# Will this change to a Trainium2 kernel pass its check?

The kernel runs 3 model parts in a row (gemma1b, dsv2, olmo1) on the 8 cores of one Trainium2 chip. It is written with Tile and Bass and kept as a source tree under src/, which a build step joins into one file. The check builds it, runs it in the instruction-level simulator with the race detector on, and compares the outputs with a reference. The source before the change passes.

## The change

~~~diff
--- a/src/common/consts.py
+++ b/src/common/consts.py
@@ -18,15 +18,17 @@
     "turn32": (CONST + 1024, [128, 128], BF16),
     "turn64": (CONST + 1280, [128, 128], BF16),
     "gain": (CONST + 1536, [128, ROWS], F32),
-    "mask1": (CONST + 1920, [128, 384], BF16),
-    "mask2": (CONST + 2688, [128, 2, 256], BF16),
-    "cos2": (CONST + 3712, [128, 256], BF16),
-    "sin2": (CONST + 4224, [128, 256], BF16),
-    "pos": (CONST + 4736, [128, 4], F32),
+    "mask1": (CONST + 1920, [128, 2, 384], BF16),
+    "mask2": (CONST + 3456, [128, 2, 256], BF16),
+    "cos2": (CONST + 4480, [128, 256], BF16),
+    "sin2": (CONST + 4992, [128, 256], BF16),
+    "pos": (CONST + 5504, [128, 6], F32),
     "eps": (CONST + 7424, [128, 4], F32),
     "ones32": (CONST + 7456, [128, 1], F32),
-    "cos1": (CONST + 4768, [128, 48], BF16),
-    "sin1": (CONST + 4864, [128, 48], BF16),
+    "cos1": (CONST + 5536, [128, 48], BF16),
+    "sin1": (CONST + 5632, [128, 48], BF16),
+    "cosq": (CONST + 5728, [128, 192], BF16),
+    "sinq": (CONST + 6112, [128, 192], BF16),
     "y0t": (CONST + 6528, [128, 9, 48], BF16),
 }
 EPS = [1152 * 1e-6, 256 * 1e-6, 2048 * 1e-6, 512 * 1e-6]
--- a/src/common/setup.py
+++ b/src/common/setup.py
@@ -8,8 +8,9 @@
 TEMPS = {
     "grow": (AT, [128, 128], BF16),
     "key1": (AT + 256, [128, 8, 48], I32),
-    "late": (AT + 1792, [128, 384], F32),
+    "late": (AT + 8448, [128, 2, 384], F32),
     "own": (AT + 3328, [128, 2, 128], BF16),
+    "query": (AT + 7424, [128, 2, 2, 128], BF16),
     "turns": (AT + 3840, [128, 256], F32),
     "grow2": (AT + 4864, [128, 128], BF16),
     "key2": (AT + 5120, [128, 8, 32], I32),
@@ -30,7 +31,9 @@
     for i, name in enumerate(("cos", "sin")):
         mine = ins["gemma1b_" + name].rearrange("(j c) d -> c j d", c=8)[bass.ds(pid, 1), :, :]
         nc.sync.dma_start(t.own[:48, i, :], mine.rearrange("o j d -> (o j) d"))
-    nc.sync.dma_start(c.pos[:, 2:4], t.where[:, bass.ds(pid * 2 + 2, 2)])
+        tiles = ins["gemma1b_" + name].rearrange("(s k p) d -> s p k d", s=2, p=96)
+        nc.sync.dma_start(t.query[:96, i, :, :], tiles[bass.ds(pid % 2, 1), :, :, :].rearrange("o p k d -> (o p) k d"))
+    nc.sync.dma_start(c.pos[:, 2:6], t.where[:, bass.ds(pid * 4 + 2, 4)])
 def load_rest(nc, ins, c, t):
     nc.gpsimd.iota(t.key1[:], [[1, 8], [8, 48]], base=0, channel_multiplier=0)
     nc.gpsimd.dma_start(t.turns[:], t.tables[:, 128:384])
@@ -52,7 +55,7 @@
             dve.up(nc.vector.tensor_scalar(c.gain[:, at : at + count], got[:, at - first : at - first + count], added, factor, ALU.add, ALU.mult))
 def fill_first(nc, lanes, arena, c, t):
     b = arena.banks
-    uses = [c.eps, c.ident, c.ones, c.ident32, c.gain, c.cos1, c.sin1, t.grow, t.own, b[0], b[2]]
+    uses = [c.eps, c.ident, c.ones, c.ident32, c.gain, c.cos1, c.sin1, c.cosq, c.sinq, t.grow, t.own, t.query, b[0], b[2]]
     with lanes.section("setup", uses) as s:
         pe, act, dve = s.pe, s.act, s.dve
         nc.vector.memset(c.ones[:], 1.0)
@@ -63,21 +66,27 @@
         rows = pe.up(nc.tensor.transpose(half(b[0])[:, 0:LATER], t.grow[:LATER, :], c.ident[:LATER, :LATER]))
         for i in range(2):
             last = nc.tensor.transpose(half(b[2])[:, 64 * i : 64 * i + 48], t.own[:48, i, :], c.ident[:48, :48])
+            for k in range(2):
+                at = 128 + 192 * i + 96 * k
+                last = nc.tensor.transpose(half(b[2])[:, at : at + 96], t.query[:96, i, k, :], c.ident[:96, :96])
         own = pe.up(last)
         nc.scalar.wait_ge(pe.sem, own)
         nc.scalar.copy(c.cos1[:], half(b[2])[:, 0:48])
-        act.up(nc.scalar.copy(c.sin1[:], half(b[2])[:, 64:112]))
+        nc.scalar.copy(c.sin1[:], half(b[2])[:, 64:112])
+        nc.scalar.copy(c.cosq[:], half(b[2])[:, 128:320])
+        act.up(nc.scalar.copy(c.sinq[:], half(b[2])[:, 320:512]))
         nc.vector.wait_ge(pe.sem, rows)
         gains(nc, dve, c, half(b[0]), 0, LATER)
 def mask(nc, lanes, c, t):
     with lanes.section("setup.mask", [c.mask1, c.pos, t.key1, t.late]) as s:
         dve = s.dve
         key = t.key1[:].rearrange("p c j -> p (c j)")
-        late = dve.up(nc.vector.tensor_scalar(t.late[:], key, c.pos[:, 2:3], None, ALU.is_gt))
-        nc.vector.wait_ge(dve.sem, late)
-        out = dve.up(nc.vector.scalar_tensor_tensor(t.late[:], key, c.pos[:, 3:4], t.late[:], ALU.is_le, ALU.add))
-        nc.vector.wait_ge(dve.sem, out)
-        dve.up(nc.vector.tensor_scalar(c.mask1[:], t.late[:], FAR, None, ALU.mult))
+        for g in range(2):
+            late = dve.up(nc.vector.tensor_scalar(t.late[:, g, :], key, c.pos[:, 2 + 2 * g : 3 + 2 * g], None, ALU.is_gt))
+            nc.vector.wait_ge(dve.sem, late)
+            out = dve.up(nc.vector.scalar_tensor_tensor(t.late[:, g, :], key, c.pos[:, 3 + 2 * g : 4 + 2 * g], t.late[:, g, :], ALU.is_le, ALU.add))
+            nc.vector.wait_ge(dve.sem, out)
+            dve.up(nc.vector.tensor_scalar(c.mask1[:, g, :], t.late[:, g, :], FAR, None, ALU.mult))
 def fill_rest(nc, lanes, arena, c, t):
     b = arena.banks
     uses = [c.ident, c.ones32, c.turn32, c.turn64, c.gain, c.mask2, c.cos2, c.sin2, c.pos, t.turns, t.grow2, t.key2, t.cs2, t.cs2r, b[1], b[3]]
--- a/src/common/tables.py
+++ b/src/common/tables.py
@@ -13,6 +13,8 @@
     p = np.arange(128)
     cols = [8 * (p % 32) + p // 32 + 4 * tile for tile in range(2)]
     for c in range(8):
-        cols += [8 * (p % 48) + c, 8 * (p % 48) + c - 256]
+        for g in range(2):
+            at = 192 * (c % 2) + 8 * (p % 24) + 4 * g + p // 24
+            cols += [at, at - 256]
     return np.stack(cols, axis=1).astype(np.float32)
 
--- a/src/gemma1b/attn_out.py
+++ b/src/gemma1b/attn_out.py
@@ -1,17 +1,25 @@
 from src.common.consts import ALU, GELU, gain
 from src.common import norms
-from src.gemma1b.config import OWN, TILES
+from src.gemma1b.config import HEADS, OWN, TILES, TURN
 def run(env, m):
     nc, lanes, c, b = env.nc, env.lanes, env.c, env.banks
-    uses = [m.sq, m.xg, m.rs, m.t, m.xt, m.x1, m.h2, c.ones, c.gain, c.eps, b[6], b[7], b[5]]
+    uses = [m.ysums, c.ident, m.sq, m.xg, m.rs, m.t, m.xt, m.x1, m.h2, c.ones, c.gain, c.eps, b[6], b[7], b[5]]
     with lanes.section("gemma.attn_out", uses) as s:
         pe, act, dve = s.pe, s.act, s.dve
-        y = b[6][:, : OWN * TILES].rearrange("p (n t) -> p n t", n=TILES)
-        sq = act.up(norms.squares(nc, m.sq[:], y))
+        for i in range(2):
+            for h in range(HEADS):
+                at = TURN * TILES * i
+                last = nc.tensor.matmul(b[6][:, at : at + TURN * TILES], c.ident[:, :], m.ysums[:, 2 * h + i, :, :], start=h == 0, stop=h == HEADS - 1)
+        full = pe.up(last)
+        y = b[6][:, : OWN * TILES].rearrange("p (s n t) -> p n s t", s=2, n=TILES)
+        halves = lambda ap: ap.rearrange("p n (s t) -> p n s t", s=2)
+        nc.scalar.wait_ge(pe.sem, full)
+        sq = act.up(norms.squares(nc, halves(m.sq[:]), y))
         nc.tensor.wait_ge(act.sem, sq)
         total = pe.up(norms.total(nc, c.ones, b[7][:, :OWN], lambda k: m.sq[:, k, :], TILES))
         nc.vector.wait_ge(act.sem, sq)
-        yg = dve.up(nc.vector.tensor_tensor(m.xg[:], y, norms.over_tokens(gain(c, "gemma1b_g_a2"), OWN), ALU.mult))
+        gains = gain(c, "gemma1b_g_a2").unsqueeze(2).unsqueeze(3).to_broadcast([128, TILES, 2, TURN])
+        yg = dve.up(nc.vector.tensor_tensor(halves(m.xg[:]), y, gains, ALU.mult))
         root = norms.root(nc, s, m.rs[:], b[7][:, :OWN], c.eps[:, 0:1], (pe, total))
         nc.vector.wait_ge(act.sem, root)
         nc.vector.wait_ge(dve.sem, yg)
--- a/src/gemma1b/config.py
+++ b/src/gemma1b/config.py
@@ -4,5 +4,6 @@
 FIRST = 32
 HIDDEN = 864
 HIDDEN_TILES = [(m * 128, min(128, HIDDEN - m * 128)) for m in range(7)]
-EPS = 1e-6
+TURN = 24
+QUERIES = 8 * TURN
 
--- a/src/gemma1b/entry.py
+++ b/src/gemma1b/entry.py
@@ -2,12 +2,12 @@
 from src.common import norms
 from src.common.arena import half
 from src.common.consts import ALU, gain
-from src.gemma1b.config import OWN, TILES
+from src.gemma1b.config import OWN, TILES, TURN
 def load(nc, ins, m, pid):
     nc.sync.dma_start(m.xo[:OWN, :], ins["gemma1b_x"].rearrange("(j c) d -> c j d", c=8)[bass.ds(pid, 1), :, :].rearrange("o j d -> (o j) d"))
 def run(env, m):
     nc, lanes, c, b = env.nc, env.lanes, env.c, env.banks
-    with lanes.section("gemma.entry", [m.xo, m.xt, m.sq, m.xg, m.rs, m.ho, c.ident, c.ones, c.gain, c.eps, b[6], b[7]]) as s:
+    with lanes.section("gemma.entry", [m.xo, m.xt, m.sq, m.xg, m.rs, m.hmine, c.ident, c.ones, c.gain, c.eps, b[6], b[7]]) as s:
         pe, act, dve = s.pe, s.act, s.dve
         for k in range(TILES):
             last = nc.tensor.transpose(half(b[6])[:, 48 * k : 48 * k + 48], m.xo[:OWN, 128 * k : 128 * k + 128], c.ident[:OWN, :OWN])
@@ -23,5 +23,10 @@
         root = norms.root(nc, s, m.rs[:], b[7][:, :OWN], c.eps[:, 0:1], (pe, total))
         nc.vector.wait_ge(act.sem, root)
         nc.vector.wait_ge(dve.sem, xg)
-        dve.up(nc.vector.tensor_tensor(m.ho[:], m.xg[:], norms.over_tiles(m.rs[:], TILES), ALU.mult))
+        halves = lambda ap: ap.rearrange("p n (s t) -> p s n t", s=2)
+        for i in range(2):
+            got = dve.up(nc.vector.tensor_tensor(m.hmine[:, i, :, :], halves(m.xg[:])[:, i, :, :], norms.over_tiles(m.rs[:, TURN * i : TURN * i + TURN], TILES), ALU.mult))
+        nc.vector.wait_ge(dve.sem, got)
+        copies = m.hmine[:, 0:2, :, :].rearrange("p s n t -> p (s n t)").unsqueeze(1).to_broadcast([128, 3, 432])
+        dve.up(nc.vector.tensor_copy(m.hmine[:, 2:8, :, :].rearrange("p (r s) n t -> p r (s n t)", r=3), copies))
 
--- a/src/gemma1b/keys.py
+++ b/src/gemma1b/keys.py
@@ -3,17 +3,17 @@
 from src.gemma1b.config import OWN, TILES
 def run(env, m):
     nc, lanes, c, b = env.nc, env.lanes, env.c, env.banks
-    uses = [m.ho, m.wk, m.wv, m.kprod, m.ksq, m.krs, m.kvo, c.ones, c.gain, c.eps, c.cos1, c.sin1, *b[:4]]
+    uses = [m.hmine, m.wk, m.wv, m.kprod, m.ksq, m.krs, m.kvo, c.ones, c.gain, c.eps, c.cos1, c.sin1, *b[:4]]
     with lanes.section("gemma.keys", uses) as s:
         pe, act, dve = s.pe, s.act, s.dve
         ready = []
         for part in range(2):
             for k in range(TILES):
-                last = nc.tensor.matmul(b[part][:, :OWN], m.wk[:, k, 128 * part : 128 * part + 128], m.ho[:, k, :], start=k == 0, stop=k == TILES - 1)
+                last = nc.tensor.matmul(b[part][:, :OWN], m.wk[:, k, 128 * part : 128 * part + 128], m.hmine[:, 0:2, k, :], start=k == 0, stop=k == TILES - 1)
             ready.append(pe.up(last))
         for part in range(2):
             for k in range(TILES):
-                last = nc.tensor.matmul(b[2][:, OWN * part : OWN * part + OWN], m.wv[:, k, 128 * part : 128 * part + 128], m.ho[:, k, :], start=k == 0, stop=k == TILES - 1)
+                last = nc.tensor.matmul(b[2][:, OWN * part : OWN * part + OWN], m.wv[:, k, 128 * part : 128 * part + 128], m.hmine[:, 0:2, k, :], start=k == 0, stop=k == TILES - 1)
         values = pe.up(last)
         lo, hi = b[0][:, :OWN], b[1][:, :OWN]
         prod = lambda i: m.kprod[:, i, :]
--- a/src/gemma1b/layer.py
+++ b/src/gemma1b/layer.py
@@ -1,17 +1,14 @@
-from src.common.stream import columns
 from src.gemma1b.config import HIDDEN_TILES
 def rows(env, name):
     return env.ins["gemma1b_" + name].rearrange("(k p) n -> p k n", p=128)
 def attention_loads(env, m):
-    wq = rows(env, "w_q")
-    singles = [(m.wk, rows(env, "w_k")), (m.wv, rows(env, "w_v")), (m.wq0, wq[:, :, 0:512]), (m.wq1, wq[:, :, 512:1024]), (m.wo, rows(env, "w_o"))]
-    return [[load] for load in singles]
+    return [[(w, rows(env, name))] for w, name in ((m.wk, "w_k"), (m.wv, "w_v"), (m.wq, "w_q"), (m.wo, "w_o"))]
 def lift_loads(env, m):
-    return [columns(m.gate, rows(env, "w_gate"), 3), columns(m.up, rows(env, "w_up"), 3)]
+    return [[(m.gate, rows(env, "w_gate"))], [(m.up, rows(env, "w_up"))]]
 def lower_loads(env, m):
     down = env.ins["gemma1b_w_down"]
     full = len(HIDDEN_TILES) - 1
     tail = HIDDEN_TILES[-1][1]
     body = down[: 128 * full, :].rearrange("(k p) n -> p k n", p=128)
-    return [[*columns(m.down, body, 4, m.down[:, :full, :]), (m.down, down[128 * full :, :], m.down[:tail, full, :])]]
+    return [[(m.down, body, m.down[:, :full, :]), (m.down, down[128 * full :, :], m.down[:tail, full, :])]]
 
--- a/src/gemma1b/mix.py
+++ b/src/gemma1b/mix.py
@@ -1,23 +1,19 @@
-from src.gemma1b.config import HEADS, OWN, TILES
+from src.common import ffn
+from src.gemma1b.config import QUERIES as Q, TILES
 def run(env, m):
-    nc, lanes, c, b = env.nc, env.lanes, env.c, env.banks
-    uses = [m.v, m.pt, m.mix, m.wo, b[4], b[5], b[6]]
-    with lanes.section("gemma.mix", uses) as s:
-        pe, act, dve = s.pe, s.act, s.dve
+    nc, b = env.nc, env.banks
+    with env.lanes.section("gemma.mix", [m.v, m.pt, m.mix, m.wo, m.yhead, b[0], b[1], b[3], *b[4:8]]) as s:
+        ready = []
         for part in range(2):
             for i in range(3):
-                last = nc.tensor.matmul(b[4 + part][:, :192], m.v[:, i, 128 * part : 128 * part + 128], m.pt[:, i, :], start=i == 0, stop=i == 2)
-            pe.up(last)
-        mix = m.mix[:].rearrange("p (h part) t -> p part h t", part=2)
-        views = [b[4 + part][:, :192].rearrange("p (h t) -> p h t", h=HEADS) for part in range(2)]
-        nc.scalar.wait_ge(pe.sem, 1)
-        act.up(nc.scalar.copy(mix[:, 0, :, :], views[0]))
-        nc.vector.wait_ge(pe.sem, 2)
-        dve.up(nc.vector.tensor_copy(mix[:, 1, :, :], views[1]))
-        nc.tensor.wait_ge(act.sem, 1)
-        nc.tensor.wait_ge(dve.sem, 1)
-        for n in range(TILES):
-            for k in range(2 * HEADS):
-                last = nc.tensor.matmul(b[6][:, OWN * n : OWN * n + OWN], m.wo[:, k, 128 * n : 128 * n + 128], m.mix[:, k, :], start=k == 0, stop=k == 2 * HEADS - 1)
-        pe.up(last)
+                last = nc.tensor.matmul(b[part][:, :Q], m.v[:, i, 128 * part : 128 * part + 128], m.pt[:, i, :], start=i == 0, stop=i == 2)
+            full = s.pe.up(last)
+            nc.vector.wait_ge(s.pe.sem, full)
+            ready.append(s.dve.up(nc.vector.tensor_copy(m.mix[:, part, :], b[part][:, :Q])))
+        ffn.lower(
+            nc, s, b[3:8], range(TILES), 2,
+            lambda n, k: m.wo[:, k, 128 * n : 128 * n + 128],
+            lambda k: m.mix[:, k, :], ready,
+            lambda n: m.yhead[:, :, n, :], Q, lambda bank: bank.rearrange("p (c t) -> p c t", c=8),
+        )
 
--- a/src/gemma1b/plan.py
+++ b/src/gemma1b/plan.py
@@ -2,9 +2,8 @@
 TABLE = {
     "wk": (W, [128, 9, 256], BF16),
     "wv": (W + 4608, [128, 9, 256], BF16),
-    "wq0": (W + 9216, [128, 9, 512], BF16),
-    "wq1": (W + 18432, [128, 9, 512], BF16),
-    "wo": (W + 27648, [128, 8, 1152], BF16),
+    "wq": (W + 9216, [128, 9, 256], BF16),
+    "wo": (W + 13824, [128, 2, 1152], BF16),
     "gate": (W + 46080, [128, 9, 864], BF16),
     "up": (W + 61632, [128, 9, 864], BF16),
     "down": (W + 77184, [128, 7, 1152], BF16),
@@ -13,14 +12,15 @@
     "sq": (A + 4032, [128, 9, 48], BF16),
     "xg": (A + 4896, [128, 9, 48], F32),
     "rs": (A + 49600, [128, 48], F32),
-    "ho": (A + 6624, [128, 9, 48], BF16),
-    "kprod": (A + 7488, [128, 4, 48], F32),
-    "ksq": (A + 8256, [128, 2, 48], BF16),
-    "krs": (A + 8448, [128, 48], F32),
-    "kvo": (A + 8640, [128, 4, 48], BF16),
-    "kvall": (A + 9024, [128, 8, 4, 48], BF16),
-    "vt": (A + 12096, [128, 2, 384], BF16),
-    "v": (A + 13632, [128, 3, 256], BF16),
+    "kprod": (A + 6624, [128, 4, 48], F32),
+    "ksq": (A + 7392, [128, 2, 48], BF16),
+    "krs": (A + 7584, [128, 48], F32),
+    "kvo": (A + 7776, [128, 4, 48], BF16),
+    "kvall": (A + 8160, [128, 8, 4, 48], BF16),
+    "hmine": (A + 11232, [128, 8, 9, 24], BF16),
+    "hq": (A + 39712, [128, 8, 9, 24], BF16),
+    "vt": (A + 47008, [128, 2, 384], BF16),
+    "v": (A + 43168, [128, 3, 256], BF16),
     "qprod": (A + 15168, [128, 4, 192], F32),
     "qsq": (A + 18240, [128, 2, 192], BF16),
     "qrs": (A + 19008, [128, 192], F32),
@@ -30,7 +30,9 @@
     "pn": (A + 26688, [128, 2, 384], BF16),
     "pt": (A + 28224, [128, 3, 192], BF16),
     "st": (A + 29376, [128, 16], F32),
-    "mix": (A + 29440, [128, 8, 48], BF16),
+    "mix": (A + 29440, [128, 2, 192], BF16),
+    "yhead": (A + 15168, [128, 8, 9, 24], BF16),
+    "ysums": (A + 20544, [128, 8, 9, 24], BF16),
     "t": (A + 30208, [128, 9, 48], F32),
     "h2": (A + 31936, [128, 9, 48], BF16),
     "x1": (A + 45280, [128, 9, 48], F32),
--- a/src/gemma1b/queries.py
+++ b/src/gemma1b/queries.py
@@ -1,23 +1,20 @@
 from src.common.consts import gain
 from src.common import heads
-from src.gemma1b.config import HEADS, OWN, TILES
+from src.gemma1b.config import QUERIES as Q, TILES
 def run(env, m):
     nc, lanes, c, b = env.nc, env.lanes, env.c, env.banks
-    uses = [m.ho, m.wq0, m.wq1, m.qprod, m.qsq, m.qrs, m.qt, c.ones, c.gain, c.eps, c.cos1, c.sin1, b[5], b[6], b[7]]
+    uses = [m.hq, m.wq, m.qprod, m.qsq, m.qrs, m.qt, c.ones, c.gain, c.eps, c.cosq, c.sinq, b[5], b[6], b[7]]
     with lanes.section("gemma.queries", uses) as s:
         ready = []
         for part in range(2):
-            for h in range(HEADS):
-                w = (m.wq0, m.wq1)[h // 2]
-                at = 256 * (h % 2) + 128 * part
-                for k in range(TILES):
-                    last = nc.tensor.matmul(b[5 + part][:, OWN * h : OWN * h + OWN], w[:, k, at : at + 128], m.ho[:, k, :], start=k == 0, stop=k == TILES - 1)
+            for k in range(TILES):
+                last = nc.tensor.matmul(b[5 + part][:, :Q], m.wq[:, k, 128 * part : 128 * part + 128], m.hq[:, :, k, :], start=k == 0, stop=k == TILES - 1)
             ready.append(s.pe.up(last))
-        lo, hi = b[5][:, :192], b[6][:, :192]
-        view = lambda ap: ap.rearrange("p (h t) -> p h t", h=HEADS)
-        every = lambda ap: ap.unsqueeze(1).to_broadcast([128, HEADS, OWN])
+        lo, hi = b[5][:, :Q], b[6][:, :Q]
+        view = lambda ap: ap.rearrange("p (c t) -> p c t", c=8)
+        order = lambda ap: ap.rearrange("p (t c) -> p c t", c=8)
         counts = heads.squares(nc, s, m.qsq, lo, hi, ready)
-        turned = heads.turn(nc, s, view(lo), view(hi), gain(c, "gemma1b_g_qn"), every(c.cos1[:]), every(c.sin1[:]), lambda i: view(m.qprod[:, i, :]), counts)
-        total = heads.totals(nc, s, c.ones, b[7][:, :192], m.qsq, counts)
-        heads.finish(nc, s, m.qt, lambda i: m.qprod[:, i, :], m.qrs[:], b[7][:, :192], total, turned, c.eps[:, 1:2])
+        turned = heads.turn(nc, s, view(lo), view(hi), gain(c, "gemma1b_g_qn"), order(c.cosq[:]), order(c.sinq[:]), lambda i: view(m.qprod[:, i, :]), counts)
+        total = heads.totals(nc, s, c.ones, b[7][:, :Q], m.qsq, counts)
+        heads.finish(nc, s, m.qt, lambda i: m.qprod[:, i, :], m.qrs[:], b[7][:, :Q], total, turned, c.eps[:, 1:2])
 
--- a/src/gemma1b/scores.py
+++ b/src/gemma1b/scores.py
@@ -16,7 +16,7 @@
         done = []
         for g in range(2):
             st = m.st[:ROWS, 4 * g : 4 * g + 4]
-            done.append(softmax.rows(nc, s, b[g][:ROWS, :384], c.mask1[:ROWS, :], m.sm[:ROWS, g, :], m.p[:ROWS, g, :], m.pn[:ROWS, g, :], st, ready[g]))
+            done.append(softmax.rows(nc, s, b[g][:ROWS, :384], c.mask1[:ROWS, g, :], m.sm[:ROWS, g, :], m.p[:ROWS, g, :], m.pn[:ROWS, g, :], st, ready[g]))
         nc.tensor.wait_ge(dve.sem, packed)
         for i in range(3):
             for part in range(2):
--- a/src/main.py
+++ b/src/main.py
@@ -3,7 +3,9 @@
 ALL = ("core_a", "core_b", "hbm")
 def input_shard_spec():
     columns, rows = (None, ALL), (ALL, None)
+    heads = ("core_a", "core_b")
     return {
+        "gemma1b_w_q": (None, heads), "gemma1b_w_o": (heads, None),
         "gemma1b_w_gate": columns, "gemma1b_w_up": columns, "gemma1b_w_down": rows,
         "dsv2_w_q": columns, "dsv2_w_lift": columns, "dsv2_w_o": rows,
         "dsv2_w_gate": columns, "dsv2_w_up": columns, "dsv2_w_down": rows,
--- a/src/schedule.py
+++ b/src/schedule.py
@@ -73,15 +73,17 @@
     nc.scalar.preload_act_table_set(LOG_EXP)
     setup.fill_first(nc, env.lanes, env.arena, env.c, t)
     g_entry.run(env, g)
-    with Round(tc, [g.kvall[:], g.hall[:]]) as r:
+    with Round(tc, [g.hq[:], g.kvall[:], g.ysums[:], g.hall[:]]) as r:
+        r.scatter(0, g.hmine[:])
         g_keys.run(env, g)
-        r.gather(0, g.kvo[:])
+        r.gather(1, g.kvo[:])
         g_queries.run(env, g)
         setup.mask(nc, env.lanes, env.c, t)
         g_scores.run(env, g)
         g_mix.run(env, g)
+        r.scatter(2, g.yhead[:])
         g_attn_out.run(env, g)
-        r.gather(1, g.h2[:])
+        r.gather(3, g.h2[:])
         setup.fill_rest(nc, env.lanes, env.arena, env.c, t)
 def dsv2_attention(env, d, g):
     nc, tc = env.nc, env.tc
~~~

## Review

The diff moves or adds many offsets in src/gemma1b/plan.py, and its hunks leave out the lines between qrs and pn. Which byte ranges do the unchanged entries of that table hold, and do the moved and added ones now lie on a tile of another entry?

~~~text
$ cat -n src/gemma1b/plan.py | sed -n '1,60p'
1	from src.common.arena import BF16, F32, WEIGHT as W, WORK as A
2	TABLE = {
3	    "wk": (W, [128, 9, 256], BF16),
4	    "wv": (W + 4608, [128, 9, 256], BF16),
5	    "wq0": (W + 9216, [128, 9, 512], BF16),
6	    "wq1": (W + 18432, [128, 9, 512], BF16),
7	    "wo": (W + 27648, [128, 8, 1152], BF16),
8	    "gate": (W + 46080, [128, 9, 864], BF16),
9	    "up": (W + 61632, [128, 9, 864], BF16),
10	    "down": (W + 77184, [128, 7, 1152], BF16),
11	    "xo": (A, [128, 1152], BF16),
12	    "xt": (A + 2304, [128, 9, 48], F32),
13	    "sq": (A + 4032, [128, 9, 48], BF16),
14	    "xg": (A + 4896, [128, 9, 48], F32),
15	    "rs": (A + 49600, [128, 48], F32),
16	    "ho": (A + 6624, [128, 9, 48], BF16),
17	    "kprod": (A + 7488, [128, 4, 48], F32),
18	    "ksq": (A + 8256, [128, 2, 48], BF16),
19	    "krs": (A + 8448, [128, 48], F32),
20	    "kvo": (A + 8640, [128, 4, 48], BF16),
21	    "kvall": (A + 9024, [128, 8, 4, 48], BF16),
22	    "vt": (A + 12096, [128, 2, 384], BF16),
23	    "v": (A + 13632, [128, 3, 256], BF16),
24	    "qprod": (A + 15168, [128, 4, 192], F32),
25	    "qsq": (A + 18240, [128, 2, 192], BF16),
26	    "qrs": (A + 19008, [128, 192], F32),
27	    "qt": (A + 19776, [128, 2, 192], BF16),
28	    "sm": (A + 20544, [128, 2, 384], F32),
29	    "p": (A + 23616, [128, 2, 384], F32),
30	    "pn": (A + 26688, [128, 2, 384], BF16),
31	    "pt": (A + 28224, [128, 3, 192], BF16),
32	    "st": (A + 29376, [128, 16], F32),
33	    "mix": (A + 29440, [128, 8, 48], BF16),
34	    "t": (A + 30208, [128, 9, 48], F32),
35	    "h2": (A + 31936, [128, 9, 48], BF16),
36	    "x1": (A + 45280, [128, 9, 48], F32),
37	    "hall": (A + 32800, [128, 8, 9, 48], BF16),
38	    "act": (A, [128, 3, 256], F32),
39	    "hida": (A + 3072, [128, 7, 256], BF16),
40	    "hidb": (A + 39712, [128, 7, 128], BF16),
41	    "parta": (A + 6912, [128, 8, 9, 32], BF16),
42	    "partb": (A + 41504, [128, 8, 9, 16], BF16),
43	    "sumsa": (A + 20544, [128, 8, 9, 32], BF16),
44	    "sumsb": (A + 49792, [128, 8, 9, 16], BF16),
45	    "fold": (A + 11520, [128, 9, 32], F32),
46	    "fsq": (A + 12672, [128, 9, 32], BF16),
47	    "nat": (A + 47008, [128, 1152], BF16),
48	}
~~~

The table answers part: with the diff's offsets yhead (15168 to 18624) lies on qprod and qsq, and ysums (20544 to 24000) on sm and p; hq (39712 to 43168) shares bytes with hidb and partb. Peers fill hq and ysums through Round. Where are Round and scatter defined, and which files use them?

~~~text
$ grep -rnE 'Round|scatter\(|gather\(|\bAT\b|AT =' src
src/olmo1/output.py:2:from src.common.exchange import Round
src/olmo1/output.py:20:    with Round(tc, [m.yall[:SEQS, :, :]]) as r:
src/olmo1/output.py:21:        r.gather(0, m.y[:SEQS, :], "R p f -> S p R f")
src/gemma1b/ffn.py:5:AT = [at for at, _ in HIDDEN_TILES]
src/gemma1b/ffn.py:10:        lambda i, k: m.gate[:, k, AT[i] : AT[i] + ROWS[i]],
src/gemma1b/ffn.py:11:        lambda i, k: m.up[:, k, AT[i] : AT[i] + ROWS[i]],
src/schedule.py:35:from src.common.exchange import Round, on_rank0
src/schedule.py:51:        with Round(tc, [d.sums[:], d.hall2[:]]) as r:
src/schedule.py:52:            r.scatter(0, d.part[:])
src/schedule.py:56:            r.gather(1, d.h[:])
src/schedule.py:76:    with Round(tc, [g.kvall[:], g.hall[:]]) as r:
src/schedule.py:78:        r.gather(0, g.kvo[:])
src/schedule.py:84:        r.gather(1, g.h2[:])
src/schedule.py:88:    with Round(tc, [g.sumsa[:], d.hall[:], d.latall[:], g.sumsb[:]]) as r:
src/schedule.py:89:        r.scatter(0, g.parta[:])
src/schedule.py:96:        r.gather(1, d.h[:])
src/schedule.py:98:        r.gather(2, d.lat[:])
src/schedule.py:103:        r.scatter(3, g.partb[:])
src/schedule.py:112:    with Round(tc, [d.sumsa[:], o.hall[:], o.mixall[:], d.sumsb[:]]) as r:
src/schedule.py:113:        r.scatter(0, d.parta[:])
src/schedule.py:119:        r.gather(1, o.h[:])
src/schedule.py:127:        r.gather(2, o.mix[:])
src/schedule.py:129:        r.scatter(3, d.partb[:])
src/common/setup.py:7:AT = WEIGHT + 136320
src/common/setup.py:9:    "grow": (AT, [128, 128], BF16),
src/common/setup.py:10:    "key1": (AT + 256, [128, 8, 48], I32),
src/common/setup.py:11:    "late": (AT + 1792, [128, 384], F32),
src/common/setup.py:12:    "own": (AT + 3328, [128, 2, 128], BF16),
src/common/setup.py:13:    "turns": (AT + 3840, [128, 256], F32),
src/common/setup.py:14:    "grow2": (AT + 4864, [128, 128], BF16),
src/common/setup.py:15:    "key2": (AT + 5120, [128, 8, 32], I32),
src/common/setup.py:16:    "cs2": (AT + 6144, [128, 2, 2, 32], BF16),
src/common/setup.py:17:    "cs2r": (AT + 6400, [128, 2, 2, 4, 32], BF16),
src/common/exchange.py:4:class Round:
src/common/exchange.py:16:    def gather(self, i, mine, pattern="R p n t -> S p R n t"):
src/common/exchange.py:18:    def scatter(self, i, mine, pattern="R p S n t -> S p R n t"):
~~~

Round and its scatter and gather stand in src/common/exchange.py from line 4, and src/schedule.py uses two to four exchanges inside one Round. What does a scatter move from rank R to rank S, and what makes a peer hold back a write into hq or ysums until the receiver has opened that tile?

~~~text
$ cat -n src/common/exchange.py | sed -n '1,60p'
1	from concourse import mybir
2	from concourse.libnrt import get_dma_mask_from_physical, logical_to_physical_core_id, PhysicalAddress
3	CHIP = [list(range(8))]
4	class Round:
5	    def __init__(self, tc, into):
6	        self.tc, self.into = tc, into
7	    def __enter__(self):
8	        self.ctx = self.tc.collective(replica_groups=CHIP, shared_outs=self.into, sems=len(self.into))
9	        self.cc = self.ctx.__enter__()
10	        return self
11	    def __exit__(self, *exc):
12	        return self.ctx.__exit__(*exc)
13	    def _send(self, i, mine, **how):
14	        count = self.cc.remote_dma_broadcast_einops(self.into[i], mine, remote_sem=self.cc.sems[i], **how)
15	        self.cc.wait_inc(self.cc.sems[i], count, acquire=[self.into[i]])
16	    def gather(self, i, mine, pattern="R p n t -> S p R n t"):
17	        self._send(i, mine, repeat=pattern)
18	    def scatter(self, i, mine, pattern="R p S n t -> S p R n t"):
19	        self._send(i, mine, rearrange=pattern)
20	def _route(arm, rank):
21	    phys = logical_to_physical_core_id(arm.logical - arm.logical % 8 + rank, arm.node_id_4)
22	    to = PhysicalAddress.from_phys(phys, node_id=arm.node_id_4)
23	    return to.pnc, to.rid, get_dma_mask_from_physical(int(arm) % 128, phys)
24	def to_rank0(tc, every, mine):
25	    nc = tc.nc
26	    nc.sync.dma_start(every[0], mine)
27	    with tc.collective(replica_groups=CHIP, shared_outs=[every[:]], sems=1, stream="rows") as cc:
28	        (arrived,) = cc.sems
29	        for arm in tc.SwitchCoreId(engines=[mybir.EngineType.Pool], n=128):
30	            rank = arm.logical % 8
31	            if rank:
32	                pid, rid, mask = _route(arm, 0)
33	                cc.remote_dma(every[rank], mine, remote_sem=arrived, pid=pid, routing_id=rid, dma_engine_mask=mask)
34	            else:
35	                cc.wait_entry_barrier(synchronizes=[every[:]])
36	                phys = [logical_to_physical_core_id(arm.logical + r, arm.node_id_4) for r in range(8)]
37	                total = sum(get_dma_mask_from_physical(p, phys[0]).bit_count() for p in phys[1:])
38	                cc.wait_inc(arrived, total, acquire=[every[:]])
39	def on_rank0(tc, body):
40	    for arm in tc.SwitchCoreId(engines=[mybir.EngineType.SP], n=128):
41	        if arm.logical % 8 == 0:
42	            body()
~~~

The grep placed the changed Round at src/schedule.py line 76 and further Rounds at lines 51, 88 and 112. In what order do the loads, setup parts, sections and exchanges run from line 36 on, and where do the tiles of src/gemma1b/plan.py get made?

~~~text
$ cat -n src/schedule.py | sed -n '1,80p'
1	import src.dsv2.attn_out as d_attn_out
2	import src.dsv2.entry as d_entry
3	import src.dsv2.ffn as d_ffn
4	import src.dsv2.fold as d_fold
5	import src.dsv2.keys as d_keys
6	import src.dsv2.latent as d_latent
7	import src.dsv2.layer as d_layer
8	import src.dsv2.mix as d_mix
9	import src.dsv2.output as d_output
10	import src.dsv2.plan as d_plan
11	import src.dsv2.queries as d_queries
12	import src.dsv2.scores as d_scores
13	import src.gemma1b.attn_out as g_attn_out
14	import src.gemma1b.entry as g_entry
15	import src.gemma1b.ffn as g_ffn
16	import src.gemma1b.fold as g_fold
17	import src.gemma1b.keys as g_keys
18	import src.gemma1b.layer as g_layer
19	import src.gemma1b.mix as g_mix
20	import src.gemma1b.output as g_output
21	import src.gemma1b.plan as g_plan
22	import src.gemma1b.queries as g_queries
23	import src.gemma1b.scores as g_scores
24	import src.olmo1.cache as o_cache
25	import src.olmo1.entry as o_entry
26	import src.olmo1.layer as o_layer
27	import src.olmo1.mix as o_mix
28	import src.olmo1.output as o_output
29	import src.olmo1.plan as o_plan
30	import src.olmo1.scores as o_scores
31	import src.olmo1.token as o_token
32	from src.common import setup
33	from src.common.consts import GELU, LOG_EXP, SILU
34	from src.common.env import Env
35	from src.common.exchange import Round, on_rank0
36	def run(tc, ins, outs, stack):
37	    nc = tc.nc
38	    env = Env(tc, ins, stack)
39	    g = env.arena.lay("gemma", g_plan.TABLE)
40	    d = env.arena.lay("dsv2", d_plan.TABLE)
41	    o = env.arena.lay("olmo", o_plan.TABLE)
42	    t = setup.place(nc, env.arena)
43	    with tc.manual_schedule():
44	        gemma_attention(env, g, t)
45	        env.stream.run(g_layer.lower_loads(env, g))
46	        env.stream.run(d_layer.attention_loads(env, d))
47	        g_ffn.first(env, g)
48	        d_ffn.prepare(env, d)
49	        env.stream.run(d_layer.lift_loads(env, d))
50	        dsv2_attention(env, d, g)
51	        with Round(tc, [d.sums[:], d.hall2[:]]) as r:
52	            r.scatter(0, d.part[:])
53	            env.stream.run(o_layer.loads(env, o))
54	            g_fold.run(env, g, second=True)
55	            d_attn_out.run(env, d)
56	            r.gather(1, d.h[:])
57	            o_cache.run(env, o)
58	        store0 = g_output.run(env, g, outs[0])
59	        d_ffn.first(env, d)
60	        y1, store1 = tail(env, d, o, outs)
61	        o_output.clear(env, o)
62	        on_rank0(tc, lambda: (store0(), o_output.residual(env, o, y1), store1()))
63	        o_output.finish(env, o, outs[2])
64	def gemma_attention(env, g, t):
65	    nc, tc = env.nc, env.tc
66	    setup.load_first(nc, env.ins, env.c, t)
67	    setup.load_rest(nc, env.ins, env.c, t)
68	    pid = nc.sync.partition_id()
69	    g_entry.load(nc, env.ins, g, pid)
70	    setup.load_own(nc, env.ins, env.c, t, pid)
71	    env.stream.run(g_layer.attention_loads(env, g))
72	    env.stream.run(g_layer.lift_loads(env, g))
73	    nc.scalar.preload_act_table_set(LOG_EXP)
74	    setup.fill_first(nc, env.lanes, env.arena, env.c, t)
75	    g_entry.run(env, g)
76	    with Round(tc, [g.kvall[:], g.hall[:]]) as r:
77	        g_keys.run(env, g)
78	        r.gather(0, g.kvo[:])
79	        g_queries.run(env, g)
80	        setup.mask(nc, env.lanes, env.c, t)
~~~

exchange.py lines 7 to 19 show one collective per Round over the whole list of tiles, one semaphore per exchange, a wait after each send; the send shows no receiver check of its own. In lib, where are shared_outs and the entry barrier handled, and when is that barrier signalled relative to tiles such as ysums?

~~~text
$ grep -rnE 'shared_outs|entry_barrier|def remote_dma_broadcast_einops|def wait_inc' lib/concourse
(library or docs, not printed)
~~~

The grep pointed to lib/concourse/tile.py, with remote_dma_broadcast_einops from line 952 and an entry barrier wait made once near 938 and 994. What does the send in a Round wait for, and does the second or third send of one collective wait for the receivers again?

~~~text
$ cat -n lib/concourse/tile.py | sed -n '685,764p'
(library or docs, not printed)
~~~

Lines 685 to 764 show a barrier attached per basic block and an acquire that makes this core's later accesses of the named buffers, among other instructions, wait for the arrivals. Does the remote_dma_broadcast_einops of lib/concourse/tile.py (from line 952) wait for the receivers once per collective, or again before the send into ysums?

~~~text
$ cat -n lib/concourse/tile.py | sed -n '926,1000p'
(library or docs, not printed)
~~~

The docstring at lines 968 to 976 answers: the barrier wait rides on the collective's first operation of a basic block, so the later ysums send gets no second one. Open from the diff: ysums on sm and p, late moved to AT + 8448, sections ordering acquires, bank reuse in ffn.lower. Where are sm, p, WORK, WEIGHT, section and lower set or used?

~~~text
$ grep -rnE 'm\.sm\b|m\.p\b|^(WORK|WEIGHT|CONST|WORK_END)\b|, WORK|def section|def lower|def rows|def lay|def place|def run\(self|class (Lanes|Arena|Stream|Lane|Section|Env)|def up\(' src
src/olmo1/plan.py:1:from src.common.arena import BF16, F32, WEIGHT as W, WORK as A
src/olmo1/scores.py:7:    uses = [m.k, m.qr, m.s, m.st, m.p, m.pn, m.pt, m.new, c.ident, c.ident32, b[0], b[1], b[2], b[3], b[4]]
src/olmo1/scores.py:25:        act.up(nc.scalar.activation(m.p[:PAIRS, :], b[1][:PAIRS, :128], ACT.Exp, bias=st(2), scale=SCALE, accum_out=st(3)))
src/olmo1/scores.py:32:        a = dve.up(nc.vector.tensor_scalar(m.pn[:PAIRS, :], m.p[:PAIRS, :], st(6), None, ALU.mult))
src/gemma1b/layer.py:3:def rows(env, name):
src/gemma1b/layer.py:11:def lower_loads(env, m):
src/gemma1b/plan.py:1:from src.common.arena import BF16, F32, WEIGHT as W, WORK as A
src/gemma1b/ffn.py:32:def lower_piece(env, m, first, last):
src/gemma1b/scores.py:7:    uses = [m.qt, m.kvall, m.vt, m.v, m.sm, m.p, m.pn, m.pt, m.st, c.mask1, c.ident, *b[:5]]
src/gemma1b/scores.py:19:            done.append(softmax.rows(nc, s, b[g][:ROWS, :384], c.mask1[:ROWS, :], m.sm[:ROWS, g, :], m.p[:ROWS, g, :], m.pn[:ROWS, g, :], st, ready[g]))
src/common/arena.py:4:CONST, WORK, WEIGHT, END = 0, 8192, 62272, 212800
src/common/arena.py:5:class Arena:
src/common/arena.py:12:    def lay(self, prefix, table):
src/common/stream.py:1:class Stream:
src/common/stream.py:13:    def run(self, batches):
src/common/order.py:5:    def up(self, ins):
src/common/order.py:9:class Section:
src/common/order.py:29:class Lanes:
src/common/order.py:34:    def section(self, name, uses):
src/common/setup.py:19:def place(nc, arena):
src/common/leave.py:2:def rows(nc, s, banks, ident, src, tokens, tiles, out, first=()):
src/common/env.py:5:class Env:
src/common/ffn.py:20:def lower(nc, s, banks, outs, depth, down, hidden, ready, out, columns, view):
src/common/softmax.py:3:def rows(nc, s, bank, mask, masked, p, normed, st, ready, scale=1.0):
src/dsv2/layer.py:2:def rows(env, name):
src/dsv2/layer.py:18:def lower_loads(env, m):
src/dsv2/plan.py:1:from src.common.arena import BF16, F32, WEIGHT as W, WORK as A
src/dsv2/ffn.py:37:def lower_piece(env, m, first, last):
src/dsv2/scores.py:5:    with lanes.section("dsv2.scores", [m.q, m.kn, m.kr, m.sm, m.p, m.pn, m.pt, m.st, c.mask2, c.ident, *b[:6]]) as s:
src/dsv2/scores.py:14:            done = softmax.rows(nc, s, b[i][:, :256], c.mask2[:, i % 2, :], m.sm[:, i, :], m.p[:, i, :], m.pn[:, i, :], m.st[:, 4 * i : 4 * i + 4], full[i])
src/build.py:181:    def place(name):
~~~

Scores line 19 hands sm and p to softmax.rows at src/common/softmax.py line 3; arena.py line 4 gives WORK 8192, WEIGHT 62272, END 212800, so late ends at 62272 + 136320 + 8448 + 3072 = 210112, below END. Which engines write and read sm and p there, and is anything ordered with other cores?

~~~text
$ cat -n src/common/softmax.py | sed -n '1,30p'
1	from src.common.consts import ACT, ALU
2	LOW = -3.0e38
3	def rows(nc, s, bank, mask, masked, p, normed, st, ready, scale=1.0):
4	    act, dve = s.act, s.dve
5	    nc.vector.wait_ge(s.pe.sem, ready)
6	    top = dve.up(nc.vector.tensor_tensor_reduce(masked, bank, mask, 1.0, LOW, ALU.add, ALU.max, st[:, 0:1]))
7	    nc.vector.wait_ge(dve.sem, top)
8	    top = dve.up(nc.vector.tensor_scalar(st[:, 1:2], st[:, 0:1], -scale, None, ALU.mult))
9	    nc.scalar.wait_ge(dve.sem, top)
10	    got = act.up(nc.scalar.activation(p, masked, ACT.Exp, bias=st[:, 1:2], scale=scale, accum_out=st[:, 2:3]))
11	    nc.vector.wait_ge(act.sem, got)
12	    inv = dve.up(nc.vector.reciprocal(st[:, 3:4], st[:, 2:3]))
13	    nc.vector.wait_ge(dve.sem, inv)
14	    return dve.up(nc.vector.tensor_scalar(normed, p, st[:, 3:4], None, ALU.mult))
~~~

Softmax lines 5 to 14 answer: VectorE writes sm at line 6, ScalarE reads sm and writes p at line 10, VectorE reads p at line 14, and the waits name the section's pe, act and dve alone. From src/common/order.py lines 9 to 34: what does a section wait for from its uses, and does it reach a peer's write?

~~~text
$ cat -n src/common/order.py | sed -n '1,60p'
1	ENGINES = ("pe", "act", "dve", "pool")
2	class Line:
3	    def __init__(self, sem):
4	        self.sem, self.n = sem, 0
5	    def up(self, ins):
6	        ins.then_inc(self.sem, 1)
7	        self.n += 1
8	        return self.n
9	class Section:
10	    def __init__(self, tc, name, sems, uses):
11	        self.tc, self.name, self.uses, self.done = tc, name, list(uses), {}
12	        self.lines = {e: Line(sems[e]) for e in ENGINES}
13	        self.early = set()
14	    def __enter__(self):
15	        self.pe, self.act, self.dve, self.pool = (self.lines[e] for e in ENGINES)
16	        self.ctx = self.tc.tile_critical(name=self.name, done=self.done)
17	        self.ctx.__enter__()
18	        return self
19	    def free(self, line, count, *tensors):
20	        self.done.setdefault((line.sem, count), []).extend(t[:] for t in tensors)
21	        self.early |= {id(t) for t in tensors}
22	    def __exit__(self, *exc):
23	        if exc[0] is None:
24	            last = [t[:] for t in self.uses if id(t) not in self.early]
25	            for line in self.lines.values():
26	                if line.n:
27	                    self.done.setdefault((line.sem, line.n), []).extend(last)
28	        return self.ctx.__exit__(*exc)
29	class Lanes:
30	    RING = 4
31	    def __init__(self, tc):
32	        self.tc, self.turn = tc, 0
33	        self.sets = [{e: tc.alloc_semaphore(f"lane_{e}{i}") for e in ENGINES} for i in range(self.RING)]
34	    def section(self, name, uses):
35	        sems = self.sets[self.turn % self.RING]
36	        self.turn += 1
37	        return Section(self.tc, name, sems, uses)
~~~

Section lines 16 to 27 answer: uses are released at the section's own counts through tile_critical, and those lines name no peer. The diff's mix now calls ffn.lower (src/common/ffn.py line 20) with five banks, depth 2 and ready as VectorE counts. Which line does lower wait on, and does a bank or yhead write there lose its wait?

~~~text
$ cat -n src/common/ffn.py | sed -n '1,60p'
1	from src.common.consts import ALU
2	def lift(nc, s, banks, tiles, depth, gate, up, moving, act_fn, act, hidden, columns):
3	    pe, sc, dve = s.pe, s.act, s.dve
4	    ring, counts = len(banks), []
5	    for i, (m, rows) in enumerate(tiles):
6	        bank = banks[i % ring]
7	        if i >= ring:
8	            nc.tensor.wait_ge(dve.sem, counts[i - ring])
9	        for at, w in ((0, gate), (256, up)):
10	            for k in range(depth):
11	                last = nc.tensor.matmul(bank[: w(m, k).shape[-1], at : at + columns], w(m, k), moving(k), start=k == 0, stop=k == depth - 1)
12	        full = pe.up(last)
13	        nc.scalar.wait_ge(pe.sem, full)
14	        if i >= ring:
15	            nc.scalar.wait_ge(dve.sem, counts[i - ring])
16	        lit = sc.up(nc.scalar.activation(act(i % ring)[:rows, :columns], bank[:rows, :columns], act_fn))
17	        nc.vector.wait_ge(sc.sem, lit)
18	        counts.append(dve.up(nc.vector.tensor_tensor(hidden(m), act(i % ring)[:rows, :columns], bank[:rows, 256 : 256 + columns], ALU.mult)))
19	    return counts
20	def lower(nc, s, banks, outs, depth, down, hidden, ready, out, columns, view):
21	    pe, sc, dve = s.pe, s.act, s.dve
22	    ring, freed = len(banks), []
23	    for i, n in enumerate(outs):
24	        bank = banks[i % ring]
25	        if i >= ring:
26	            line, count = freed[i - ring]
27	            nc.tensor.wait_ge(line.sem, count)
28	        for k in range(depth):
29	            if i == 0 and ready:
30	                nc.tensor.wait_ge(dve.sem, ready[k])
31	            last = nc.tensor.matmul(bank[:, :columns], down(n, k), hidden(k), start=k == 0, stop=k == depth - 1)
32	        full = pe.up(last)
33	        if i % 2:
34	            nc.vector.wait_ge(pe.sem, full)
35	            freed.append((dve, dve.up(nc.vector.tensor_copy(out(n), view(bank[:, :columns])))))
36	        else:
37	            nc.scalar.wait_ge(pe.sem, full)
38	            freed.append((sc, sc.up(nc.scalar.copy(out(n), view(bank[:, :columns])))))
39	def fold(nc, pe, ident, bank, parts, columns):
40	    for r in range(8):
41	        last = nc.tensor.matmul(bank[:, :columns], ident[:, :], parts(r), start=r == 0, stop=r == 7)
42	    return pe.up(last)
~~~

Lines 20 to 38 close lower: PE waits at line 30 on VectorE for both mix parts, and bank reuse waits on freed at line 27. Open: when a core signals that ysums may be written. In lib/concourse/tile.py, which lines say what the entry's ready signal waits for, and whether it covers accesses traced after the collective opens?

~~~text
$ grep -rnE '[Rr]eady signal|earlier accesses|peers may write|entry barrier|may write|overlap.*shared|synchronizes=.*shared_outs' lib/concourse/tile.py
(library or docs, not printed)
~~~

The lines show a ready signal on the Pool queue that peers' transfers wait for (605 to 622, 1712), but not whether it covers accesses traced after the opening; that it precedes scores stays likely. Softmax waits only locally, and ysums lies on sm and p. Does the check report unordered access to those bytes? Bank loans among sections and Tile's handling of raw overlaps were not read.

## Verdict

1. The change puts hq, kvall, ysums and hall into one Round. ysums starts at A + 20544 and spans 8*9*24*2 = 3456 bytes, to A + 24000. sm holds 20544 to 23616, and p starts at 23616 (plan.py 28-29), so peers write over both.
2. Before, the Round received into kvall and hall, at 9024 to 12096 and 32800 to 39712, clear of sm and p.
3. tile.py 968-976: the entry barrier wait rides on the collective's first operation of a basic block. That is now the hmine send; the yhead send gets no second wait. The ready signal likely precedes scores, which are traced after the Round opens.
4. softmax.py 5-14 writes sm and p and reads them behind local pe, act and dve waits. A peer's yhead send needs this core's hmine and kvo, both sent before its scores, and nothing later. A fast peer can thus write ysums while a slow core still uses sm or p. exchange.py 15 makes later local accesses of the acquired tile wait for the arrivals, and scores is traced before the ysums one. The race detector should fire.
5. Closed: lower waits at ffn.py 27 and 30, 33-38; late ends at 210112, below END 212800 (arena.py 4). yhead over qprod and qsq is local; its order rests on sections (order.py 16-27), likely sound.
6. Open: Tile's treatment of overlapping tiles, and whether the head and half order matches the ranks. The race weighs most.

Forecast: data race.

## The check

~~~text
tile_stack_gemma1b_dsv2_olmo1.py: 49 modules, 1451 lines
E   concourse.bass_interp.WorkerRaceCondition: Worker process crashed during simulation: 1 (exit code 1), 2 (exit code 1), 3 (exit code 1), 4 (exit code 1), 5 (exit code 1), 6 (exit code 1), 7 (exit code 1), 8 (exit code 1)
E   Worker 1 raised bass_rust.RaceCondition: Multi-core race on timed_kernel/gemma_ysums_144: prior op issued by core 0, current op issued by core 6 (detected on core 0)
E   WRITE(timed_kernel/gemma_ysums_144) without proper synchronization with prior op READ(timed_kernel/gemma_sm_137) which is core 0 Activation instruction #25, but this WRITE is only synchronized with core 0 Activation instructions through #19.
E   Prior Instruction I-535 : ACT Activation wait:S[lane_dve1]>=12 out=[dt.float32@timed_kernel/gemma_p_138_set+384:[[768, 96], [1, 384]], dt.float32@timed_kernel/gemma_st_141_set+6:[[16, 96], [1, 1]]] in=[dt.float32@timed_kernel/gemma_sm_137_set+384:[[768, 96], [1, 384]], dt.float32@timed_kernel/gemma_st_141_set+5:[[16, 96], [1, 1]], 1, 0] func=ActivationFunctionType.Exp  update:S[lane_act1]++1 layer=timed_kernel
E   Current Instruction I-621 :  PL RemoteDMABroadcastHostgenTriggerAnt wait:S[DMAHOSTGEN1_88]>=16 out=[dt.bfloat16@timed_kernel/gemma_ysums_144_set:[[1728, 128], [1, 1728]]] in=[dt.bfloat16@timed_kernel/gemma_yhead_143_set:[[1728, 128], [1, 1728]]] contiguous_bytes=432 remote_sem=127 remote_sem_name=collective_2_88 local_sem_update=SyncUpdate(sync_type='semaphore', id=153, ant_name='DMAHOSTGEN3_88', update_mode='sem-add-imm', update_value=16, update_reg=None) src_stride_d=432 src_stride_i=262144 src_stride_j=0 dst_stride_s=432 dst_stride_i=262144 dst_stride_j=0 dim_i=128 dim_j=1 dst_shared=False cce=0 cce_dtype=0 replica_group_size=8 port_peer_only=False  layer=timed_kernel
E   Prior READ AP: PhysicalAccessPattern(ap=[[768, 96], [1, 384]], offset=384, dtype=dt.float32, dynamic_ap_info=None, memref='timed_kernel/gemma_sm_137', memsetref='timed_kernel/gemma_sm_137_set', shape_register=None, bass_ap=None)
E   Current WRITE AP: PhysicalAccessPattern(ap=[[1728, 128], [1, 216]], offset=1296, dtype=dt.bfloat16, dynamic_ap_info=None, memref='timed_kernel/gemma_ysums_144', memsetref='timed_kernel/gemma_ysums_144_set', shape_register=None, bass_ap=None)
E   Shadow view of prior READ:309
E   Shadow view of current WRITE:379
E   Prior Instruction Traceback:
E     File "test_sim_stack_gemma1b_dsv2_olmo1.py", line 1161, in test_tile_stack_gemma1b_dsv2_olmo1
E       _rtest()
E     File "test_sim_stack_gemma1b_dsv2_olmo1.py", line 867, in test_tile_stack_gemma1b_dsv2_olmo1
E       _ret = tile_stack_gemma1b_dsv2_olmo1_kernel(tc, ins, outs)
E     File "src/main.py:17, in tile_stack_gemma1b_dsv2_olmo1_kernel
E       schedule__run(tc, {name: ap for name, ap in ins.items()}, outs, stack)
E     File "src/schedule.py:44, in schedule__run
E       schedule__gemma_attention(env, g, t)
E     File "src/schedule.py:82, in schedule__gemma_attention
E       gemma1b_scores__run(env, g)
E     File "src/gemma1b/scores.py:19, in gemma1b_scores__run
E       done.append(common_softmax__rows(nc, s, b[g][:gemma1b_scores__ROWS, :384], c.mask1[:gemma1b_scores__ROWS, g, :], m.sm[:gemma1b_scores__ROWS, g, :], m.p[:gemma1b_scores__ROWS, g, :], m.pn[:gemma1b_scores__ROWS, g, :], st, ready[g]))
E     File "src/common/softmax.py:10, in common_softmax__rows
E       got = act.up(nc.scalar.activation(p, masked, common_consts__ACT.Exp, bias=st[:, 1:2], scale=scale, accum_out=st[:, 2:3]))
E   Current Instruction Traceback:
E     File "test_sim_stack_gemma1b_dsv2_olmo1.py", line 1161, in test_tile_stack_gemma1b_dsv2_olmo1
E       _rtest()
E     File "test_sim_stack_gemma1b_dsv2_olmo1.py", line 867, in test_tile_stack_gemma1b_dsv2_olmo1
E       _ret = tile_stack_gemma1b_dsv2_olmo1_kernel(tc, ins, outs)
E     File "src/main.py:17, in tile_stack_gemma1b_dsv2_olmo1_kernel
E       schedule__run(tc, {name: ap for name, ap in ins.items()}, outs, stack)
E     File "src/schedule.py:44, in schedule__run
E       schedule__gemma_attention(env, g, t)
E     File "src/schedule.py:84, in schedule__gemma_attention
E       r.scatter(2, g.yhead[:])
E     File "src/common/exchange.py:19, in scatter
E       self._send(i, mine, rearrange=pattern)
E     File "src/common/exchange.py:14, in _send
E       count = self.cc.remote_dma_broadcast_einops(self.into[i], mine, remote_sem=self.cc.sems[i], **how)
E     File "concourse/tile.py", line 989, in remote_dma_broadcast_einops
E     File "concourse/bass.py", line 830, in remote_dma_broadcast_einops
E   (The other workers' errors are in this exception's `raised`, and on stderr.)
1 failed
~~~

## Finding the cause

The message answers: core 6's yhead send (I-621, schedule.py:84) writes ysums while core 0's ScalarE exponential (I-535, softmax.py:10) reads sm, as step 4 of the verdict expected. By the diff's table the bytes from A + 49792 carry sumsb alone. Which tiles of the three plans lie at A + 40000 and beyond?

~~~text
$ grep -rnE '\(A \+ [45][0-9]{4},' src
src/olmo1/plan.py:29:    "mixall": (A + 52256, [128, 8, 2, 48], BF16),
src/gemma1b/plan.py:14:    "rs": (A + 49600, [128, 48], F32),
src/gemma1b/plan.py:22:    "vt": (A + 47008, [128, 2, 384], BF16),
src/gemma1b/plan.py:23:    "v": (A + 43168, [128, 3, 256], BF16),
src/gemma1b/plan.py:38:    "x1": (A + 45280, [128, 9, 48], F32),
src/gemma1b/plan.py:44:    "partb": (A + 41504, [128, 8, 9, 16], BF16),
src/gemma1b/plan.py:46:    "sumsb": (A + 49792, [128, 8, 9, 16], BF16),
src/gemma1b/plan.py:49:    "nat": (A + 47008, [128, 1152], BF16),
src/dsv2/plan.py:27:    "t": (A + 47008, [128, 2, 256], F32),
src/dsv2/plan.py:29:    "st": (A + 53888, [128, 16], F32),
src/dsv2/plan.py:43:    "sumsb": (A + 44576, [128, 8, 16, 26], BF16),
src/dsv2/plan.py:44:    "y1t": (A + 51232, [128, 16, 32], BF16),
~~~

That grep lists the upper tiles of each plan; the diff showed the first Round, and line 88 of the old src/schedule.py opened the next with sumsb among its tiles. Which sections and exchanges stand between the ysums read in attn_out and the opening of that next Round, and which tiles does it open to peers?

~~~text
$ cat -n src/schedule.py | sed -n '64,116p'
64	def gemma_attention(env, g, t):
65	    nc, tc = env.nc, env.tc
66	    setup.load_first(nc, env.ins, env.c, t)
67	    setup.load_rest(nc, env.ins, env.c, t)
68	    pid = nc.sync.partition_id()
69	    g_entry.load(nc, env.ins, g, pid)
70	    setup.load_own(nc, env.ins, env.c, t, pid)
71	    env.stream.run(g_layer.attention_loads(env, g))
72	    env.stream.run(g_layer.lift_loads(env, g))
73	    nc.scalar.preload_act_table_set(LOG_EXP)
74	    setup.fill_first(nc, env.lanes, env.arena, env.c, t)
75	    g_entry.run(env, g)
76	    with Round(tc, [g.hq[:], g.kvall[:], g.ysums[:], g.hall[:]]) as r:
77	        r.scatter(0, g.hmine[:])
78	        g_keys.run(env, g)
79	        r.gather(1, g.kvo[:])
80	        g_queries.run(env, g)
81	        setup.mask(nc, env.lanes, env.c, t)
82	        g_scores.run(env, g)
83	        g_mix.run(env, g)
84	        r.scatter(2, g.yhead[:])
85	        g_attn_out.run(env, g)
86	        r.gather(3, g.h2[:])
87	        setup.fill_rest(nc, env.lanes, env.arena, env.c, t)
88	def dsv2_attention(env, d, g):
89	    nc, tc = env.nc, env.tc
90	    with Round(tc, [g.sumsa[:], d.hall[:], d.latall[:], g.sumsb[:]]) as r:
91	        r.scatter(0, g.parta[:])
92	        d_layer.pack(env, d)
93	        nc.scalar.preload_act_table_set(GELU)
94	        g_ffn.lift_piece(env, g, 0, 4)
95	        nc.scalar.preload_act_table_set(LOG_EXP)
96	        g_fold.run(env, g, second=False)
97	        d_entry.run(env, d)
98	        r.gather(1, d.h[:])
99	        d_latent.run(env, d)
100	        r.gather(2, d.lat[:])
101	        nc.scalar.preload_act_table_set(GELU)
102	        g_ffn.lift_piece(env, g, 4, 7)
103	        nc.scalar.preload_act_table_set(LOG_EXP)
104	        g_ffn.lower_piece(env, g, 0, 9)
105	        r.scatter(3, g.partb[:])
106	        d_queries.run(env, d)
107	        d_ffn.prepare_lower(env, d)
108	        env.stream.run(d_layer.lower_loads(env, d))
109	        d_keys.run(env, d)
110	    d_scores.run(env, d)
111	    d_mix.run(env, d)
112	def tail(env, d, o, outs):
113	    nc, tc = env.nc, env.tc
114	    with Round(tc, [d.sumsa[:], o.hall[:], o.mixall[:], d.sumsb[:]]) as r:
115	        r.scatter(0, d.parta[:])
116	        nc.scalar.preload_act_table_set(SILU)
~~~

The grep shows, at A + 49792 and beyond in gemma1b, sumsb alone, and otherwise dsv2 and olmo1 tiles; rs ends at 49600 + 48*4 = 49792. In schedule.py, dsv2 sections and the Round that opens sumsb (line 90) are traced after attn_out (line 85). Does ysums at A + 49792 remove the race, and does any further fault appear?

The detector names core 6's remote write of ysums (I-621, schedule.py:84) against core 0's ScalarE read of sm in the exponential (I-535, softmax.py:10). The change put ysums at A + 20544, where sm starts, and it reaches over the head of p. The Round opens ysums to peers at schedule.py:76, before scores at line 82 uses sm and p. Peers need this core's hmine and kvo before they can send yhead, and both leave before its softmax finishes, so a fast peer writes too soon. Offset 49792 starts where rs ends; ysums then ends at 49792 + 3456 = 53248, where the printed gemma plan holds only sumsb, opened in the next Round at line 90, after attn_out.

~~~diff
--- a/src/gemma1b/plan.py
+++ b/src/gemma1b/plan.py
@@ -32,7 +32,7 @@
     "st": (A + 29376, [128, 16], F32),
     "mix": (A + 29440, [128, 2, 192], BF16),
     "yhead": (A + 15168, [128, 8, 9, 24], BF16),
-    "ysums": (A + 20544, [128, 8, 9, 24], BF16),
+    "ysums": (A + 49792, [128, 8, 9, 24], BF16),
     "t": (A + 30208, [128, 9, 48], F32),
     "h2": (A + 31936, [128, 9, 48], BF16),
     "x1": (A + 45280, [128, 9, 48], F32),
~~~

The check likely passes: during the first Round the bytes from A + 49792 to A + 53248 belong to ysums alone, and sumsb and the dsv2 tiles that share them are used after it. If anything is left, it is likely a mismatch of head or half order with the ranks.

~~~text
tile_stack_gemma1b_dsv2_olmo1.py: 49 modules, 1451 lines
Relative error of output 0 in the simulator: 5.047e-03
Relative error of output 1 in the simulator: 6.667e-03
Relative error of output 2 in the simulator: 7.557e-03
1 passed
~~~

## Why

The change placed the peer-filled tile ysums in src/gemma1b/plan.py at A + 20544, where sm begins, reaching into p. The Round opened at src/schedule.py:76 lists ysums, and scores uses sm and p inside it, at line 82. The failed run names core 6's yhead send (line 84) writing ysums against core 0's ScalarE read of sm at softmax.py:10: that read is Activation instruction #25, while the write was synchronized only through #19. Moving ysums alone to A + 49792 made the check pass, which bears out the placement as the cause; the runs do not isolate the overlap with p from that with sm. In this gemma attention Round, the version whose peer-filled ysums shared bytes with sm and p failed, and the versions whose peer-filled tiles lay clear of both passed.

Read before the verdict: src/gemma1b/plan.py:1-60, src/common/exchange.py:1-60, src/schedule.py:1-80, lib/concourse/tile.py:685-764, lib/concourse/tile.py:926-1000, src/common/softmax.py:1-30, src/common/order.py:1-60, src/common/ffn.py:1-60.
